# Will this change to a Trainium2 kernel pass its check?

The kernel runs 3 model parts in a row (gemma, jetmoe, whisper) on the 8 cores of one Trainium2 chip. It is written with Tile and Bass and kept as a source tree under src/, which a build step joins into one file. The check builds it, runs it in the instruction-level simulator with the race detector on, and compares the outputs with a reference. The source before the change passes.

## The change

~~~diff
--- a/src/common/arena.py
+++ b/src/common/arena.py
@@ -15,7 +15,6 @@
     def place(self, name, shape, dtype, at):
         size = product(shape[1:]) * BYTES[dtype]
         assert 0 <= at and at + size <= SBUF_BYTES and at % 32 == 0, (name, at, size)
-        print("PLACE", name, at, size)
         return self.sbuf.tile(list(shape), dtype, name=name, offset=at)
     def bank(self, name, shape, dtype, bank):
         size = product(shape[1:]) * BYTES[dtype]
--- /dev/null
+++ b/src/jetmoe/ahead.py
@@ -0,0 +1,88 @@
+from src.common.base import ALU, BF16, I32, N_CORES, P, ts
+from src.common.evacuate import copy
+from src.common.matmul import accumulate, turn
+from src.jetmoe.config import AHEAD, DSL, E, FIRST, GROUPS, NEXT_D, REST, UA
+def make_spread(k):
+    pool, at = k.nc.gpsimd, k.space.used["early"]
+    index = k.tile("early", "row_index", [E + 1, P], I32)
+    k.gate_of = k.tile("early", "gate_of", [P, P], at=at)
+    pool.iota(index[:].rearrange("p (e r) -> p e r", e=E), pattern=[[0, E], [1, P // E]], base=0, channel_multiplier=0)
+    k.spread = k.tile("early", "spread", [E + 1, P])
+    pool.tensor_scalar(k.spread[:], index[:], -1.0, None, ALU.mult)
+    block = k.spread[0:E, :]
+    pool.memset(block, 1.0)
+    pool.affine_select(
+        out=block, in_=block, pattern=[[1, P]], compare_op=ALU.is_ge, fill=0.0, base=0, channel_multiplier=-(P // E)
+    )
+    pool.affine_select(
+        out=block, in_=block, pattern=[[-1, P]], compare_op=ALU.is_ge, fill=0.0, base=P // E - 1,
+        channel_multiplier=P // E,
+    )
+def fill_table(k):
+    k.table = k.tile("late", "table", [E + 1, 2, P])
+    for n, (name, last) in enumerate((("slots", 1.0), ("gates", 0.0))):
+        k.nc.vector.memset(k.table[:, n, :], last)
+        k.nc.vector.tensor_copy(k.table[0:E, n, :], k.routing[name])
+def weigh_ahead(k):
+    ps = k.bank(4, [P, 2, P])
+    k.nc.tensor.matmul(
+        ps[:].rearrange("p a t -> p (a t)"), k.spread[:], k.table[:].rearrange("p a t -> p (a t)"), start=True, stop=True
+    )
+    copy(k.nc, "vector", k.gate_of[:], ps[:, 1, :])
+    for u in range(UA):
+        k.nc.vector.scalar_tensor_tensor(
+            k.weigh_ahead[:, u, :], ps[:, 0, :], 16.0 * u, k.gate_of[:], ALU.is_equal, ALU.mult
+        )
+def turn_rest(k, bank):
+    first, n = GROUPS[-1]
+    def products():
+        ps = k.bank(bank(), [AHEAD, n, P], BF16)
+        blocks = [k.ahead_cut[:, first + a, :] for a in range(n)]
+        k.last = turn(k.nc, [ps[:, a, :] for a in range(n)], blocks, k.const.ident)
+        return lambda: copy(k.nc, "scalar", k.ahead_send[1][:].rearrange("p (n c) -> p n c", c=P), ps[:])
+    return products
+def send_ahead(k, i, lane):
+    return k.ex.scatter(
+        k.ahead_recv[i][:], k.ahead_send[i][:], "R (u r) (S f) -> S (R r) u f", sizes=dict(u=UA), announce=False,
+        lane=lane,
+    )
+def split_columns(rank):
+    lo, hi, parts = rank * DSL, (rank + 1) * DSL, []
+    for owner in range(N_CORES):
+        for first, n, at in ((owner * FIRST, FIRST, 0), (NEXT_D + owner * REST, REST, FIRST)):
+            a, b = max(lo, first), min(hi, first + n)
+            if a < b:
+                parts.append((owner, slice(a - first + at, b - first + at), slice(a - lo, b - lo)))
+    return parts
+SPLIT_ENGINES = {
+    (0, 0): 4, (0, 1): 4, (1, 1): 2, (1, 2): 4, (1, 3): 2, (2, 3): 4, (2, 4): 4, (3, 4): 2, (3, 5): 4, (3, 6): 2,
+    (4, 6): 4, (4, 7): 4, (5, 0): 4, (5, 1): 2, (5, 2): 2, (6, 2): 2, (6, 3): 2, (6, 4): 2, (6, 5): 2, (7, 5): 2,
+    (7, 6): 2, (7, 7): 4,
+}
+def send_shared(k):
+    def moves(rank):
+        return [(to, [(k.s_ahead[:, there], k.s_send[:, 0, here])]) for to, there, here in split_columns(rank)]
+    return k.ex.route(moves, SPLIT_ENGINES, [k.s_ahead[:]], lane=False)
+def turned_pairs(k, m, tokens):
+    ident = k.const.ident[0:tokens, 0:tokens]
+    here = [(of[0:tokens, m:FIRST:2], ident) for of in (k.x_ahead, k.s_ahead)]
+    return here, [(k.ahead_recv[0][:, u, m::2], k.weigh_ahead[:, u, 0:tokens]) for u in range(UA)]
+def sum_ahead(k, bank):
+    def unit(i):
+        def products():
+            at, n = (0, FIRST) if i == 0 else (FIRST, REST)
+            ps = k.bank(bank(), [P, n])
+            pairs = [(k.const.ident[:], of[:, at : at + n]) for of in (k.x_ahead, k.s_ahead)]
+            pairs += [(k.weigh_ahead[:, u, :], k.ahead_recv[i][:, u, :]) for u in range(UA)]
+            k.last = accumulate(k.nc, ps[:], pairs)
+            return lambda: copy(k.nc, "scalar", k.ahead_out[:, at : at + n], ps[:])
+        return products
+    return [unit(i) for i in range(2)]
+def collect_ahead(k):
+    def pieces(rank):
+        return [
+            (k.y[:, 0, ts(rank, FIRST)], k.ahead_out[:, 0:FIRST]),
+            (k.y[:, 0, NEXT_D + rank * REST : NEXT_D + (rank + 1) * REST], k.ahead_out[:, FIRST:DSL]),
+        ]
+    k.ex_root.root(pieces, [k.y[:]], own=True, wait=False)
+
--- a/src/jetmoe/down.py
+++ b/src/jetmoe/down.py
@@ -42,7 +42,7 @@
         return
     nc, b = k.nc, CUT_BANKS[g][name]
     at, n = DOWN_BANKS[b]
-    getattr(nc, name).wait_ge(p.full[g], 1)
+    getattr(nc, name).wait_ge(p.full[g], 2)
     for c in range(N_CORES):
         src = bank_view(k.ps[b], n)[:, :, bass.ds(k.start_of[c], WIN)].rearrange("p a (u r) -> p a u r", u=2)
         dst = k.yw[:, at : at + n, :, c, :]
--- /dev/null
+++ b/src/whisper/fold.py
@@ -0,0 +1,42 @@
+from src.common.base import ALU, F32, ts
+from src.common.evacuate import copy, split_in_two
+from src.common.matmul import accumulate
+from src.common.norms import rsqrt_by_log, shared_moments, variance
+from src.whisper.config import CW, EPS, NK, T
+class Fold:
+    def __init__(self, k, name, tile, weights, bias):
+        self.k, self.name, self.tile, self.weights, self.bias = k, name, tile, weights, bias
+        self.width = CW * len(weights)
+    def products(self, i, gains, role):
+        if i == 0:
+            self.ps = self.k.bank(role, [2, self.width])
+        pairs = [(gains[:, a, :], self.weights[i][:, a, :]) for a in range(NK)]
+        pairs.append((self.k.second[:], self.bias[:, ts(i, CW)]))
+        self.k.last = accumulate(self.k.nc, self.ps[:, ts(i, CW)], pairs)
+    def split(self):
+        rows = self.tile(self.name + "_rows", [2, self.width], F32)
+        copy(self.k.nc, "vector", rows[:], self.ps[:])
+        self.terms = self.tile(self.name + "_terms", [2, 2, self.width])
+        split_in_two(self.k.nc, self.terms[:, 0, :], self.terms[:, 1, :], rows[:])
+    def spread(self, role):
+        k = self.k
+        self.gb = self.tile(self.name + "_gb", [T, 2, self.width], F32)
+        for n in range(2):
+            ps = k.bank(role, [T, self.width], turn=n)
+            accumulate(k.nc, ps[:], [(k.row_of[:, n, :], self.terms[:, part, :]) for part in range(2)])
+            copy(k.nc, "scalar", self.gb[:, n, :], ps[:])
+    def moments(self, shares):
+        st = self.tile(self.name + "_tot", [T, 4], F32)
+        self.nmean = shared_moments(self.k.nc, st, shares)
+        self.rstd = self.tile(self.name + "_rstd", [T, 1], F32)[:]
+        rsqrt_by_log(self.k.nc, self.rstd, variance(self.k.nc, st, EPS))
+    def apply(self, out, ps, first, n):
+        nc, cols = self.k.nc, slice(first * CW, (first + n) * CW)
+        tmp = self.tile(f"{self.name}_tmp{first}", [T, n * CW], F32)
+        nc.vector.scalar_tensor_tensor(
+            out=tmp[:], in0=self.gb[:, 0, cols], scalar=self.nmean, in1=ps, op0=ALU.mult, op1=ALU.add
+        )
+        nc.vector.scalar_tensor_tensor(
+            out=out, in0=tmp[:], scalar=self.rstd, in1=self.gb[:, 1, cols], op0=ALU.mult, op1=ALU.add
+        )
+
~~~

## Review

The change raises the wait on p.full[g] in src/jetmoe/down.py from 1 to 2, drops a print in src/common/arena.py and adds two files, src/jetmoe/ahead.py and src/whisper/fold.py. Which lines of src/ define, increment or wait on a semaphore named full, and does any line import ahead or fold?

~~~text
$ grep -rnE '\bfull\b|ahead|whisper.fold|PLACE' src
src/jetmoe/down.py:29:        ends = {sum(GROUPS[g]) - 1: p.full[g] for g in range(N_GROUPS) if COMPLETE[g] == n}
src/jetmoe/down.py:45:    getattr(nc, name).wait_ge(p.full[g], 1)
src/jetmoe/order.py:57:def tile_ahead(k, b, between=lambda: None):
src/jetmoe/plan.py:47:        for name in ("full", "cut", "turned"):
src/whisper/project.py:57:    full = k.tile("work", name + "f", [80, 2, T], F32)
src/whisper/project.py:59:        nc.vector.tensor_tensor(out=full[:, m, :], in0=yps[m][:], in1=final_res[:, m, :], op=ALU.add)
src/whisper/project.py:60:    return full
src/whisper/cross_query.py:9:    full = k.tile("work", "cqrows", [2, CW], F32)
src/whisper/cross_query.py:10:    k.last = multiply_out(k, "vector", full[:], "cq_rows", [*pairs, (k.second[:], k.b_cq[:])])
src/whisper/cross_query.py:12:    split_in_two(nc, k.cq_rows[:, 0, :], k.cq_rows[:, 1, :], full[:])
src/schedule.py:35:    jetmoe.tile_ahead(j, 0, between=lambda: run(tail, 1))
src/schedule.py:36:    jetmoe.tile_ahead(j, 1)
src/common/arena.py:18:        print("PLACE", name, at, size)
src/build.py:3:The modules import each other as usual, by full path: "from src.common.arena import place", "from src.common import arena".
src/build.py:53:                sys.exit(f"{path_of(name)}:{n.lineno}: import src modules at the top of the file, by full path")
~~~

Neither new file is imported by any printed line, and p.full appears at down.py lines 29 and 45 and as a name at plan.py line 47. Hazards to settle: a wait for 2 that never arrives, and a count reached by other increments. What does down.py line 29 attach to p.full, and how many times?

~~~text
$ cat -n src/jetmoe/down.py | sed -n '1,80p'
1	import concourse.bass as bass
2	from src.common.base import BF16, N_CORES, P, ts
3	from src.common.evacuate import copy
4	from src.common.matmul import multiply_used, turn
5	from src.common.plan import CUT_BANKS, DOWN_BANKS, TURN_BANKS
6	from src.jetmoe.config import (
7	    BATCHES, COMPLETE, DOWN, GROUPS, in_batch, N_GROUPS, N_PIECES, NF, PER_BANK, SEND_BEHIND, SPENT_FROM, WIN,
8	)
9	from src.jetmoe.plan import bank_view, block_place
10	def down_place(blk):
11	    return next((b, blk - first) for b, (first, n) in enumerate(DOWN_BANKS) if first <= blk < first + n)
12	def down_matmul(k, w, fb, blk):
13	    b, slot = down_place(blk)
14	    return multiply_used(
15	        k.nc, block_place(k.ps[b], slot), w, k.hid[:, fb, :], k.shape_reg, whole=fb == 0,
16	        start=fb == 0 and slot == 0, stop=fb == NF - 1,
17	    )
18	def down_order(n):
19	    _, rows, col, cols = DOWN[n]
20	    groups = [GROUPS[g] for g in range(N_GROUPS) if COMPLETE[g] == n]
21	    spans = [range(first - col, first - col + count) for first, count in groups] or [range(cols)]
22	    return [(a, c) for span in spans for a in range(rows) for c in span]
23	def down_pieces(k, p, pieces):
24	    seen = 0
25	    for n in pieces:
26	        row, _, col, cols = DOWN[n]
27	        piece = k.ring.take(k.nc.tensor, 2 * N_PIECES + n)
28	        order = down_order(n)
29	        ends = {sum(GROUPS[g]) - 1: p.full[g] for g in range(N_GROUPS) if COMPLETE[g] == n}
30	        for a, c in order:
31	            fb, blk = row + a, col + c
32	            need = max(down_place(blk)[0], fb // PER_BANK) + 1
33	            if n <= COMPLETE[0] and need > seen:
34	                k.nc.tensor.wait_ge(p.upped, need)
35	                seen = need
36	            mm = down_matmul(k, piece[:, ts(a * cols + c, P)], fb, blk)
37	            sems = [ends[blk]] if fb == NF - 1 and blk in ends else []
38	            done = [p.spent] if n >= SPENT_FROM else [p.spent, k.ring.freed]
39	            p.signal(mm, *(sems + done * ((a, c) == order[-1])))
40	def cut_windows(k, p, g, name):
41	    if name not in CUT_BANKS[g]:
42	        return
43	    nc, b = k.nc, CUT_BANKS[g][name]
44	    at, n = DOWN_BANKS[b]
45	    getattr(nc, name).wait_ge(p.full[g], 1)
46	    for c in range(N_CORES):
47	        src = bank_view(k.ps[b], n)[:, :, bass.ds(k.start_of[c], WIN)].rearrange("p a (u r) -> p a u r", u=2)
48	        dst = k.yw[:, at : at + n, :, c, :]
49	        last = copy(nc, name, dst, src)
50	    last.then_inc(p.cut[g], 1)
51	def turn_windows(k, p, g):
52	    nc = k.nc
53	    first, n = GROUPS[g]
54	    nc.tensor.wait_ge(p.cut[g], len(CUT_BANKS[g]))
55	    if g and TURN_BANKS[g] == TURN_BANKS[g - 1]:
56	        nc.tensor.wait_ge(p.rows[g - 1], 2)
57	    for u, b in enumerate(TURN_BANKS[g]):
58	        tb = k.ps[b][:].bitcast(BF16)
59	        blocks = [k.yw[:, first + a, u].rearrange("p s r -> p (s r)") for a in range(n)]
60	        turn(nc, [tb[:, ts(a, P)] for a in range(n)], blocks, k.const.ident, raises=(p, [p.turned[g]]))
61	def copy_rows(k, p, g, name):
62	    nc = k.nc
63	    _, n = GROUPS[g]
64	    u = 0 if name == "vector" else 1
65	    getattr(nc, name).wait_ge(p.turned[g], u + 1)
66	    i, at = in_batch(g)
67	    src, dst = k.ps[TURN_BANKS[g][u]][:].bitcast(BF16)[:, 0 : n * P], k.y_send[i][:, u, at : at + n * P]
68	    copy(nc, name, dst, src).then_inc(p.rows[g], 1)
69	def rows_done(k, p):
70	    done = {(p.rows[groups[-1]], 2): [k.y_send[i]] for i, groups in enumerate(BATCHES)}
71	    done[p.rows[N_GROUPS - 1], 2] += [k.yw, k.const.ident, k.hid, *k.ps]
72	    for n in range(SPENT_FROM, len(DOWN)):
73	        done[p.spent, n + 1] = k.ring.holding(2 * N_PIECES + n, 2 * N_PIECES + n)
74	    return done
75	def down_section(k, p):
76	    with k.sections.timed("down", rows_done(k, p)):
77	        done = 0
78	        for g in range(2):
79	            down_pieces(k, p, range(done, COMPLETE[g] + 3))
80	            turn_windows(k, p, g)
~~~

The grep showed plan.py line 47 looping over the names full, cut and turned, without showing the object made there. What kind of semaphore is created for each name, and how many per group?

~~~text
$ cat -n src/jetmoe/plan.py | sed -n '1,80p'
1	from functools import partial
2	from src.common.base import F32, N_CORES, P
3	from src.common.sections import Signals
4	from src.common.stream import Ring
5	from src.jetmoe.config import (
6	    batch_width, BATCHES, CAP, D, DSL, E, FSJ, FSL, N_BANKS, N_GROUPS, ND, NEXT_D, NF, OWN, PIECE, RING, STRIDE, T,
7	    TB,
8	)
9	MINE1 = 16384
10	KEEP_JUNK = 16384
11	def place_tiles(k):
12	    lay, batches = partial(k.space.lay, k), range(len(BATCHES))
13	    lay("xT", xT=[P, ND, T])
14	    lay("ws", ws=[P, 2, ND, FSL])
15	    k.free("xT", "ws")
16	    lay("x", F32, sg=[P, NF, CAP])
17	    k.free("x")
18	    lay("x", y=[P, TB, D])
19	    lay("xT", hid=[P, NF, CAP], yw=[P, ND, 2, N_CORES, 16])
20	    k.y_send = [k.tile("ws", f"y_send{i}", [P, 2, batch_width(i)]) for i in batches]
21	    lay("rows", hT=[P, ND, CAP], hsT=[P, 2, T], hs_last=[P, FSL])
22	    lay("keep", sx=[P, D])
23	    lay("keep", F32, sg_s=[P, FSL], sg_last=[P, FSL])
24	    lay("keep", hs=(2, [P, FSL]), s_send=[P, TB, DSL], wsd=[P, FSJ, DSL])
25	    k.junk = k.tile("keep", "junk", [P, D], at=KEEP_JUNK)
26	    lay("early", gates=[P, TB, E])
27	    k.ring = Ring(k.tc, [k.tile("ring", f"ring{i}", [P, PIECE]) for i in range(RING)])
28	    lay("hs_all", hs_all=[P, FSJ, T])
29	    lay("next", x_next=[P, NEXT_D])
30	    k.y_recv = [k.tile("recv", f"y_recv{i}", [P, 2, batch_width(i)]) for i in batches]
31	    k.mine = [
32	        k.tile(region, f"mine{i}", [OWN, batch_width(i)], at=at)
33	        for i, (region, at) in enumerate((("mine0", 0), ("x", MINE1), ("mine2", 0)))
34	    ]
35	    k.ps = [k.bank(i, [P, 512]) for i in range(N_BANKS)]
36	    k.pipe, k.sums = Pipeline(k), {}
37	def block_place(bank, slot):
38	    return bank[:, slot * STRIDE : slot * STRIDE + CAP]
39	def bank_view(bank, n, at=0, width=CAP):
40	    return bank[:, 0 : n * STRIDE].rearrange("p (a s) -> p a s", s=STRIDE)[:, :, at : at + width]
41	class Pipeline(Signals):
42	    def __init__(self, k):
43	        super().__init__()
44	        alloc = k.tc.alloc_semaphore
45	        for name in ("blocks", "gated", "upped", "filled", "taken"):
46	            setattr(self, name, alloc(name))
47	        for name in ("full", "cut", "turned"):
48	            setattr(self, name, [alloc(f"{name}{g}") for g in range(N_GROUPS)])
49	        steps = k.sections.listed("step", 5 + N_GROUPS)
50	        self.started, self.tile3, self.summed, self.sent, self.spent, *self.rows = steps
~~~

The grep named src/build.py lines 3 and 53 as the rule for imports, without showing which modules are joined. Does the build join every file below src/ or only those reached by import from src/main.py, so that the two new files matter or not?

~~~text
$ cat -n src/build.py | sed -n '1,80p'
1	"""Joins the modules under src/ into the graded kernel file: python src/build.py [output file].
2	
3	The modules import each other as usual, by full path: "from src.common.arena import place", "from src.common import arena".
4	The walk starts at src/main.py. In the joined file each module's top-level names get the module's path as a prefix, so two
5	modules may use the same name. Not supported: "import *", imports of src modules inside a function, look-ups of a
6	module's names by string (globals(), getattr on a module), assignments to another module's names.
7	"""
8	import ast
9	import json
10	import sys
11	from pathlib import Path
12	
13	SRC = Path(__file__).resolve().parent
14	NAME = (SRC / "NAME").read_text().strip()
15	FUNCS = (ast.FunctionDef, ast.AsyncFunctionDef, ast.Lambda)
16	COMPS = (ast.ListComp, ast.SetComp, ast.DictComp, ast.GeneratorExp)
17	
18	
19	def path_of(module):
20	    return SRC.parent / (module.replace(".", "/") + ".py")
21	
22	
23	def bound(nodes):
24	    """Names that these statements bind in their own scope."""
25	    out, todo = set(), list(nodes)
26	    while todo:
27	        n = todo.pop()
28	        if isinstance(n, (ast.FunctionDef, ast.AsyncFunctionDef, ast.ClassDef)):
29	            out.add(n.name)
30	        elif isinstance(n, (ast.Import, ast.ImportFrom)):
31	            out |= {(a.asname or a.name).split(".")[0] for a in n.names}
32	        elif isinstance(n, COMPS):
33	            todo += [x for x in ast.walk(n) if isinstance(x, ast.NamedExpr)]
34	        elif not isinstance(n, ast.Lambda):
35	            if isinstance(n, ast.Name) and not isinstance(n.ctx, ast.Load):
36	                out.add(n.id)
37	            if isinstance(n, (ast.ExceptHandler, ast.MatchAs, ast.MatchStar)) and n.name:
38	                out.add(n.name)
39	            todo += ast.iter_child_nodes(n)
40	    return out
41	
42	
43	class Module:
44	    def __init__(self, name):
45	        self.name, self.text = name, path_of(name).read_text()
46	        self.tree = ast.parse(self.text, str(path_of(name)))
47	        self.prefix = "" if name == "src.main" else name.removeprefix("src.").replace(".", "_") + "__"
48	        self.names, self.modules, self.drop, self.edits, self.strong, self.futures = {}, {}, [], [], set(), []
49	        for n in ast.walk(self.tree):
50	            ours = isinstance(n, ast.ImportFrom) and (n.level or (n.module or "").split(".")[0] == "src")
51	            ours = ours or isinstance(n, ast.Import) and any(a.name.split(".")[0] == "src" for a in n.names)
52	            if ours and (n not in self.tree.body or getattr(n, "level", 0)):
53	                sys.exit(f"{path_of(name)}:{n.lineno}: import src modules at the top of the file, by full path")
54	            if ours:
55	                self.drop.append(n)
56	                for a in n.names:
57	                    if isinstance(n, ast.Import):
58	                        if not a.asname:
59	                            sys.exit(f"{path_of(name)}:{n.lineno}: write 'import {a.name} as x'")
60	                        self.modules[a.asname] = a.name
61	                    elif path_of(f"{n.module}.{a.name}").exists():
62	                        self.modules[a.asname or a.name] = f"{n.module}.{a.name}"
63	                    else:
64	                        self.names[a.asname or a.name] = (n.module, a.name, n.lineno)
65	            elif isinstance(n, ast.ImportFrom) and n.module == "__future__":
66	                self.drop.append(n)
67	        self.own = bound(n for n in self.tree.body if n not in self.drop)
68	        self.imports = list(dict.fromkeys([m for m, _, _ in self.names.values()] + list(self.modules.values())))
69	
70	    def resolve(self, name, at):
71	        if name in self.own:
72	            return self.name, self.prefix + name
73	        if name not in self.names:
74	            sys.exit(f"{at}: {self.name} has no name {name}")
75	        module, there, line = self.names[name]
76	        return load(module).resolve(there, f"{path_of(self.name)}:{line}")
77	
78	    def edit(self, line, col, old, new):
79	        if new != old:
80	            self.edits.append((line, col, old, new))
~~~

build.py lines 3-6 and 68 describe a walk from src/main.py through imports, which the new files do not join on the printed lines. plan.py line 48 allocates one semaphore per group; down.py lines 37-39 signal full[g] on a last block. By how much does Signals.signal raise it?

~~~text
$ cat -n src/common/sections.py | sed -n '1,80p'
1	class Sections:
2	    def __init__(self, tc):
3	        self.tc, self.held = tc, {}
4	    def listed(self, kind, n):
5	        held = self.held.setdefault(kind, [])
6	        while len(held) < n:
7	            held.append(self.tc.alloc_semaphore(f"{kind}{len(held)}"))
8	        return held[:n]
9	    def counted(self, name, kind, n):
10	        return Section(self.tc, name, self.listed(kind, n))
11	    def timed(self, name, done):
12	        return self.tc.tile_critical(name=name, done={at: [tile[:] for tile in tiles] for at, tiles in done.items()})
13	class Signals:
14	    def __init__(self):
15	        self.owed = []
16	    def signal(self, instruction, *sems):
17	        queue = [*self.owed, *sems]
18	        if queue:
19	            instruction.then_inc(queue[0], 1)
20	        self.owed = queue[1:]
21	class Section:
22	    def __init__(self, tc, name, sems):
23	        self.tc, self.name, self.sems, self.done = tc, name, sems, {}
24	        self.count = [0] * len(sems)
25	    def __enter__(self):
26	        self.guard = self.tc.tile_critical(name=self.name, done=self.done)
27	        self.marker = self.guard.__enter__()
28	        return self
29	    def __exit__(self, *error):
30	        return self.guard.__exit__(*error)
31	    def mark(self, instruction, n, tiles=(), by=1):
32	        instruction.then_inc(self.sems[n], by)
33	        self.count[n] += by
34	        at = self.sems[n], self.count[n]
35	        self.done.setdefault(at, []).extend(tile[:] for tile in tiles)
36	        return at
37	    def wait(self, engine, *marks):
38	        for sem, value in marks:
39	            engine.wait_ge(sem, value)
~~~

down.py lines 18-22 and 29-39 depend on the constants GROUPS, COMPLETE, DOWN, NF, N_GROUPS and SPENT_FROM, which no printed line gives. What are their values, so that the number of signals to full[g] for each group can be counted?

~~~text
$ cat -n src/jetmoe/config.py | sed -n '1,80p'
1	from src.common.base import cut, EIGHT, N_CORES, P
2	T = 512
3	TB = T // P
4	D = 2048
5	NEXT_D = 1280
6	ND = D // P
7	E = 8
8	F = 2816
9	NF = F // P
10	FS = 1408
11	FSL = FS // N_CORES
12	FSA, FSB = P, FSL - P
13	OWN = T // N_CORES
14	EPS = 1e-5
15	CAP = 168
16	WIN = 32
17	STRIDE = 170
18	PER_BANK = 3
19	N_BANKS = 8
20	UNIT = 2048
21	PIECE = 2 * UNIT
22	N_PIECES = ND * F // PIECE
23	BLOCKS_PER_PIECE = PIECE // P
24	RING = 11
25	UP_START = 10
26	BLOCKS_BEFORE = 11
27	GROUPS = ((0, 6), (6, 6), (12, 2), (14, 2))
28	N_GROUPS = len(GROUPS)
29	BATCHES = ((0,), (1,), (2, 3))
30	DOWN = (
31	    [(r, 2, 0, 16) for r in range(0, 16, 2)]
32	    + [(16, 3, 0, 6), (19, 3, 0, 6)]
33	    + [(16, 3, 6, 6), (19, 3, 6, 6)]
34	    + [(16, 3, 12, 4), (19, 2, 12, 4), (21, 1, 12, 4)]
35	)
36	SPENT_FROM = len(DOWN) - RING
37	RING_PARTS = (0, 2, 6, RING, 2 * N_PIECES + len(DOWN))
38	BESIDE = dict(dmas=4, flight=6)
39	COMPLETE = (9, 11, 14, 14)
40	SEND_BEHIND = COMPLETE[1]
41	FSJ = FSL // 16
42	DSL = D // N_CORES
43	def batch_columns(i):
44	    first, (last, n) = GROUPS[BATCHES[i][0]][0], GROUPS[BATCHES[i][-1]]
45	    return slice(first * P, (last + n) * P)
46	def batch_width(i):
47	    return batch_columns(i).stop - batch_columns(i).start
48	def in_batch(g):
49	    i = next(i for i, groups in enumerate(BATCHES) if g in groups)
50	    return i, GROUPS[g][0] * P - batch_columns(i).start
51	def input_shard_spec():
52	    return {
53	        **cut("w_gate w_up w_down", EIGHT, None, None),
54	        **cut("w_sg w_su w_sd", None, EIGHT),
55	    }
~~~

down.py lines 41-43 cut a bank only for a name in CUT_BANKS[g], imported from src/common/plan.py, and line 54 waits for len(CUT_BANKS[g]). Which engines and banks does each group have there, and which engines therefore wait on full[g]?

~~~text
$ cat -n src/common/plan.py | sed -n '1,80p'
1	from src.common.arena import check_apart
2	CONST = (210688, 2304)
3	GEMMA = {
4	    "h2": (0, 18432),
5	    "hid0": (18432, 18432),
6	    "hid1": (36864, 18432),
7	    "hid2": (55296, 18432),
8	    "hid3": (73728, 18432),
9	    "wo": (92160, 9216),
10	    "wr": (101376, 9216),
11	    "w0": (110592, 24576),
12	    "w1": (135168, 24576),
13	    "w2": (159744, 24576),
14	    "keep": (184320, 26368),
15	}
16	GEMMA_Y = (162176, 18432)
17	JETMOE = {
18	    "ring": (0, 90112),
19	    "hs_all": (90112, 11264),
20	    "mine2": (105472, 1024),
21	    "mine0": (159744, 1536),
22	    "xT": (110592, 16384),
23	    "recv": (126976, 8192),
24	    "rows": (135168, 8064),
25	    "ws": (143232, 11264),
26	    "early": (154496, 5248),
27	    "x": (162176, 18432),
28	    "late": (180608, 3712),
29	    "keep": (184320, 23808),
30	    "next": (208128, 2560),
31	}
32	DENSE = {"w": (110592, 24576), "hid": (143232, 11264), "x": (188416, 19712)}
33	WHISPER = {
34	    "remote": (0, 32768),
35	    "first": (32768, 57344),
36	    "memT": (90112, 15360),
37	    "late": (106496, 28672),
38	    "early": (135168, 8064),
39	    "wide": (143232, 15744),
40	    "work": (180608, 27520),
41	    "x": (208128, 2560),
42	}
43	GEMMA_BANKS = {
44	    "xT": (0, 1, 6), "rot": 7, "k": 2, "v": 3, "q": (4, 5),
45	    "scores": 6, "turned": 1, "mix": 7,
46	    "gain": (2, 3), "y": (2, 3), "row_y": 1, "row_x": 1, "sum_y": 0, "sum_x": 6, "x1T": 0, "r2": 6,
47	    "w_gate": (4, 2), "w_up": (5, 3),
48	    "w_gate_piped": (0, 2, 4), "w_up_piped": (1, 3, 5),
49	    "y2": (6, 5), "row_z": (0, 0, 0, 1), "sum_z": (7, 2, 7, 0),
50	}
51	DOWN_BANKS = ((0, 3), (3, 3), (6, 3), (9, 3), (12, 2), (14, 2))
52	CUT_BANKS = ({"vector": 0, "scalar": 1}, {"vector": 2, "scalar": 3}, {"vector": 4}, {"scalar": 5})
53	TURN_BANKS = ((6, 7), (6, 7), (0, 1), (4, 5))
54	SUM_BANKS = ({"vector": 2, "scalar": 3}, {"vector": 6, "scalar": 7}, {"vector": 6}, {"scalar": 7})
55	WHISPER_BANKS = {
56	    "b_qkv": 2, "columns": 5,
57	    "x_own": 3, "hT": (7, 5), "qk": 6, "v": 7, "qk_turned": 5, "qkc_turned": 7,
58	    "self_scores": (6, 5, 7), "self_P": 6, "self_mix": 5,
59	    "project": (5, 6), "gram": 7,
60	    "memT": (0, 1),
61	    "cq_rows": 0, "cq_gb": 5, "cq": 7, "cq_turned": 7, "cqc": 5,
62	    "scores": (0, 3), "P": (0, 1, 3, 4), "norm": 0, "mix": 2, "mix_c": 5,
63	    "up_gb": 4, "x2_turned": 7, "up": (0, 1, 2, 3, 4), "ln3": 6, "down": (7, 5, 0), "reduce": 4,
64	}
65	KV_BANKS = [2, 3, 4]
66	KV_BANKS_BESIDE_SCORES = [6, 7]
67	check_apart([JETMOE[r] for r in ("ws", "early", "late")], [GEMMA[r] for r in ("hid0", "h2", "wo")])
68	check_apart([WHISPER[r] for r in ("first", "memT", "early")], [JETMOE[r] for r in ("recv", "ws", "keep")])
69	check_apart([JETMOE[r] for r in ("mine0", "mine2")], [*DENSE.values(), *(WHISPER[r] for r in WHISPER)])
70	check_apart([WHISPER[r] for r in ("remote", "first", "memT", "early")], DENSE.values())
71	check_apart([JETMOE["x"], JETMOE["next"]], [*DENSE.values(), *(WHISPER[r] for r in WHISPER if r != "x")])
72	assert GEMMA_Y == JETMOE["x"] and JETMOE["next"] == WHISPER["x"]
~~~

down.py lines 75-80 show down_section running down_pieces and then turn_windows for g in range(2), cut off at line 80. What follows on the tensor engine, and where are cut_windows and copy_rows called with which engine names?

~~~text
$ cat -n src/jetmoe/down.py | sed -n '75,130p'
75	def down_section(k, p):
76	    with k.sections.timed("down", rows_done(k, p)):
77	        done = 0
78	        for g in range(2):
79	            down_pieces(k, p, range(done, COMPLETE[g] + 3))
80	            turn_windows(k, p, g)
81	            done = COMPLETE[g] + 3
82	        down_pieces(k, p, range(done, len(DOWN)))
83	        for g in (2, 3):
84	            turn_windows(k, p, g)
85	        for name in ("vector", "scalar"):
86	            for g in (0, 1):
87	                cut_windows(k, p, g, name)
88	                copy_rows(k, p, g, name)
89	            for g in (2, 3):
90	                cut_windows(k, p, g, name)
91	            for g in (2, 3):
92	                copy_rows(k, p, g, name)
93	        k.nc.gpsimd.wait_ge(p.spent, SEND_BEHIND)
~~~

Signals.signal (sections.py lines 16-20) raises by 1 per entry; down.py lines 29-37 enter full[g] at fb 21 and the final block of a group, in the single piece COMPLETE[g] names (9, 11, 14, 14). Do the lines that call down_section, cut_windows, down_pieces or Pipeline repeat them on one Pipeline?

~~~text
$ grep -rnE 'down_section|cut_windows|down_pieces|Pipeline\(|place_tiles|\.pipe\b|getattr\(p' src
src/jetmoe/down.py:23:def down_pieces(k, p, pieces):
src/jetmoe/down.py:40:def cut_windows(k, p, g, name):
src/jetmoe/down.py:75:def down_section(k, p):
src/jetmoe/down.py:79:            down_pieces(k, p, range(done, COMPLETE[g] + 3))
src/jetmoe/down.py:82:        down_pieces(k, p, range(done, len(DOWN)))
src/jetmoe/down.py:87:                cut_windows(k, p, g, name)
src/jetmoe/down.py:90:                cut_windows(k, p, g, name)
src/jetmoe/order.py:14:from src.jetmoe.down import down_section
src/jetmoe/order.py:21:from src.jetmoe.plan import place_tiles
src/jetmoe/order.py:29:    place_tiles(k)
src/jetmoe/order.py:95:    p = k.pipe
src/jetmoe/order.py:104:    down_section(k, p)
src/jetmoe/plan.py:11:def place_tiles(k):
src/jetmoe/plan.py:36:    k.pipe, k.sums = Pipeline(k), {}
src/jetmoe/plan.py:41:class Pipeline(Signals):
src/gemma/order.py:17:from src.gemma.plan import place_tiles, XS_AT
src/gemma/order.py:26:    place_tiles(k)
src/gemma/plan.py:5:def place_tiles(k):
~~~

Which lines in docs/ describe a wait whose count is not reached inside a critical section (tile_critical, sections.py line 12), so that a build refusal can be told from a simulator stop?

~~~text
$ grep -rnE 'wait_ge|never (be )?(reach|met|satisf)|deadlock|critical section' docs
(library or docs, not printed)
~~~

order.py line 104 runs down_section once. The docs grep pointed to docs/trainium-docs/programming-models/02-tile.md lines 157 and 162 on sections with done. Which compile stops do lines 120-170 list, and does an unreached unlisted wait belong to them?

~~~text
$ cat -n docs/trainium-docs/programming-models/02-tile.md | sed -n '118,172p'
(library or docs, not printed)
~~~

sections.py lines 16-20 keep unsent increments in owed, which can carry full[g] to a later instruction. Which lines of src/jetmoe call signal or pass raises, and can any of them enter full[g] a second time?

~~~text
$ grep -rnE '\.signal\(|raises=|\.owed' src
src/jetmoe/down.py:39:            p.signal(mm, *(sems + done * ((a, c) == order[-1])))
src/jetmoe/down.py:60:        turn(nc, [tb[:, ts(a, P)] for a in range(n)], blocks, k.const.ident, raises=(p, [p.turned[g]]))
src/jetmoe/shared.py:53:    accumulate(k.nc, shared_down_place(k), pairs, start=False, raises=(p, [p.summed]), skip_group_check=True)
src/common/sections.py:15:        self.owed = []
src/common/sections.py:17:        queue = [*self.owed, *sems]
src/common/sections.py:20:        self.owed = queue[1:]
src/common/stream.py:58:        self.signals.signal(instruction, *sems, *([] if self.left[piece] else [self.ring.freed]))
src/common/matmul.py:3:def accumulate(nc, out, pairs, start=True, stop=True, raises=None, **how):
src/common/matmul.py:8:            raises[0].signal(last, *(raises[1] if n == len(pairs) - 1 else ()))
src/common/matmul.py:20:def turn(nc, outs, blocks, ident, raises=None):
src/common/matmul.py:25:            raises[0].signal(last, *(raises[1] if n == len(outs) - 1 else ()))
~~~

The signal lines show full[g] entered at down.py line 37 and nowhere else in src/, turn raising turned[g] and shared.py line 53 raising summed. rows_done lists no full. Does the changed kernel stop on the wait for 2, and at build or in the simulator?

## Verdict

1. The change raises the wait on p.full[g] in cut_windows (down.py line 45) from 1 to 2. It drops a print in arena.py and adds ahead.py and fold.py, which the grep over src/ shows no module importing; build.py walks imports from src/main.py.
2. Before: the grep over src/ shows full at down.py lines 29 and 45, and its allocation is at plan.py lines 47-48. Each group has its own semaphore. Signals.signal adds 1 per entry (sections.py lines 16-20).
3. Count: line 37 enters full[g] when fb is 21 (NF - 1, NF = 2816 / 128) and blk ends the group (5, 11, 13, 15). down_order visits each pair once, and COMPLETE (9, 11, 14, 14) names one piece per group. down_section runs pieces 0-11, 12-13 and 14, each once; order.py line 104 calls it once. The total for each group is 1.
4. Other increments: the raises lines carry turned (down.py line 60) and summed (shared.py line 53); owed delays an entry and adds none.
5. Now: vector and scalar stop at full[0] >= 2. cut[0] is not raised, so turn_windows on tensor waits at line 54 for 2, and rows is not raised.
6. full is no key of rows_done, so the compile stop in 02-tile.md for a section whose increments can be counted as short of the highest value listed does not concern it. No new bytes are shared and the stronger wait opens no race. The risk that fires is a wait for ever, likely found in the simulator.

Forecast: deadlock.

## The check

~~~text
tile_stack_gemma_jetmoe_whisper.py: 50 modules, 3109 lines
E   concourse.bass_interp.DeadlockException: Deadlock detected!
Core 3 deadlocked waiting for Sem196 (full0), sem=1 is_ge 2 in I-6274
Core 3 deadlocked waiting for Sem196 (full0), sem=1 is_ge 2 in I-6239
Core 3 deadlocked waiting for Sem213 (step8), sem=0 is_ge 2 in I-25124
Core 3 deadlocked waiting for Sem210 (step5), sem=0 is_ge 2 in I-6386
Core 3 deadlocked waiting for Sem200 (cut0), sem=0 is_ge 2 in I-6176
(cores stuck: [0, 1, 2, 3, 4, 5, 6, 7]; every core's waits and its program are in check.log)
1 failed
~~~

## Finding the cause

The kernel stopped in the run, not in the build: full0 stands at 1 against a wait for 2, and cut0 at 0 against 2. That is the count of one raise per group worked out from down.py lines 29-39. Does the check pass once line 45 asks for that one raise?

The message shows two instructions of core 3 waiting for full0 at 1 against 2, and another waiting for cut0 at 0 against 2. down.py line 37 enters full[g] on one matmul per group (fb 21, last block of the group, in the piece COMPLETE[g]), and Signals.signal raises it by 1. The change made line 45 wait for 2. The vector and scalar engines, which cut_windows names for group 0 through CUT_BANKS, stop there, so line 50 does not raise cut[0]. Line 54 then holds the tensor engine, waiting for len(CUT_BANKS[0]), which is 2. step5 and step8, at 0 against 2, are rows[0] and rows[3] by plan.py lines 49-50, raised in copy_rows behind the same wait.

~~~diff
--- a/src/jetmoe/down.py
+++ b/src/jetmoe/down.py
@@ -42,7 +42,7 @@
         return
     nc, b = k.nc, CUT_BANKS[g][name]
     at, n = DOWN_BANKS[b]
-    getattr(nc, name).wait_ge(p.full[g], 2)
+    getattr(nc, name).wait_ge(p.full[g], 1)
     for c in range(N_CORES):
         src = bank_view(k.ps[b], n)[:, :, bass.ds(k.start_of[c], WIN)].rearrange("p a (u r) -> p a u r", u=2)
         dst = k.yw[:, at : at + n, :, c, :]
~~~

The build should join the same modules, and the wait on full[g] should be met by its single raise, so vector and scalar should cut their windows and raise cut[g]. The tensor engine should go on to the transposes, and the check likely passes, since the two added files remain outside the build.

~~~text
tile_stack_gemma_jetmoe_whisper.py: 50 modules, 3109 lines
Relative error of output 0 in the simulator: 7.891e-03
Relative error of output 1 in the simulator: 8.938e-03
Relative error of output 2 in the simulator: 1.003e-02
1 passed
~~~

## Why

In src/jetmoe/down.py, down_pieces enters full[g] on one matmul per group: the last block of the group at fb 21, in the piece that COMPLETE[g] names. Signals.signal in src/common/sections.py raises it by 1 per entry. The change made cut_windows wait for 2 at line 45. The run stopped with full0 at 1 against a wait for 2 in two instructions of core 3. In cut_windows, the increment of cut[0] stands behind that wait, and the run showed cut0 at 0 against 2, the count that turn_windows waits for at line 54. With line 45 back at 1 and the rest of the change left in place, the check passed, which isolates that line as the cause.

Read before the verdict: src/jetmoe/down.py:1-80, src/jetmoe/plan.py:1-80, src/build.py:1-80, src/common/sections.py:1-80, src/jetmoe/config.py:1-80, src/common/plan.py:1-80, src/jetmoe/down.py:75-130, docs/trainium-docs/programming-models/02-tile.md:118-172.
